# Will this change to a Trainium2 kernel pass its check?

The kernel runs 3 model parts in a row (gptneo, yuan, nllbd) on the 8 cores of one Trainium2 chip. It is written with Tile and Bass and kept as a source tree under src/, which a build step joins into one file. The check builds it, runs it in the instruction-level simulator with the race detector on, and compares the outputs with a reference. The source before the change passes.

## The change

~~~diff
--- a/src/common/arena.py
+++ b/src/common/arena.py
@@ -105,7 +105,7 @@
     "y_pn": (1, (128,), F32),
     **{f"y_sc{i}": (2 + i, (4, 4, 32), F32) for i in range(2)},
     **{f"y_mx{i}": ((0, 6)[i], (128,), F32) for i in range(2)},
-    **{f"y_y1{c}": (2 + c, (128,), F32) for c in range(2)},
+    **{f"y_y1{c}": ((2, 5)[c], (128,), F32) for c in range(2)},
     "n_u0": (0, (256,), F32),
     "n_u1": (4, (256,), F32),
     "n_mx": (0, (128,), F32),
--- a/src/nllbd/plan.py
+++ b/src/nllbd/plan.py
@@ -4,7 +4,7 @@
 SEMS += ["n_ht", "n_hida", "n_hidv", "n_dn", "n_dna", "n_dnv", "n_y2", "n_y2e"]
 SITES = ("a", "c", "m")
 SLOTS = [f"n_pay_{s}" for s in SITES] + ["n_mix_a", "n_mix_c", "n_parts", "n_y2_all"]
-MEM, W_CK, W_CV, W_QKV, W_CQ = 25, 26, 27, 32, 35
+MEM, W_CK, W_CV, W_QKV, W_CQ = 24, 25, 26, 31, 35
 W_O, W_UP, W_CO, W_DOWN = 36, 37, 38, 39
 WIDTH = {"a": 384, "c": 128, "m": 512}
 COL = {"a": 0, "c": 384, "m": 512}
--- a/src/schedule.py
+++ b/src/schedule.py
@@ -55,7 +55,6 @@
     warm.run(core, 3, "warm", core.mem["y_v1"][:, 0, :])
     output.run(core, 0)
     norms.send(core, 0, core.mem["y1_own"][:, 0:128], core.mem["y1_own"][:, 0:128])
-    output.run(core, 1)
 def decode(core):
     mem = core.mem
     w = mem["n_w_qkv"].rearrange("p r n -> p (r n)")[:, 0:512]
@@ -66,7 +65,7 @@
     attend.run(core, 0)
     prepare.row(core, 1, 0)
     prepare.row(core, 1, 1)
-    warm.run(core, 3, "warm", w)
+    output.run(core, 1)
     residual.add(core, 0)
     norms.send(core, 1, mem["n_x"], mem["n_x_bf"])
     residual.keep(core, 0)
--- a/src/yuan/output.py
+++ b/src/yuan/output.py
@@ -12,10 +12,10 @@
 def run(core, c):
     pe, dve, mem, sem = core.nc.tensor, core.nc.vector, core.mem, core.sem
     acc, mix, w = mem[f"y_y1{c}"], mem["y_mix"], mem["y_w_o"][:, :, c, :]
-    i = W_O + c
+    i = W_O[c]
     pe.wait_ge(sem[RING_NAMES[i % RING]], 16 * (i // RING + 1))
     pe.wait_ge(sem["y_soft"], 16)
-    pe.wait_ge(sem["n_meme"], 5)
+    pe.wait_ge(sem["n_ptv"], c)
     pe.wait_ge(sem["y_res"], 1)
     pe.matmul(acc, mem["ident"], mem["y0_res"][:, c, :], start=True, stop=False)
     pe.wait_ge(sem["y_mixes"], ARRIVED)
--- a/src/yuan/plan.py
+++ b/src/yuan/plan.py
@@ -2,7 +2,8 @@
 SEMS = ["y_kt", "y_kta", "y_ktv", "y_norm", "y_tp", "y_hTa", "y_hTv", "y_proj", "y_rot", "y_qkv", "y_q", "y_qe", "y_sn", "y_sc"]
 SEMS += ["y_qx", "y_soft", "y_exp", "y_dg", "y_pv", "y_pn", "y_mx", "y_mix", "y_out", "y_y1", "y_res"]
 SLOTS = ["y_mixes", "y_y1_all"]
-K0, W_QKV, K1, V0, W_O, SOURCES, V1 = 8, 12, 15, 19, 23, 25, 28
+K0, W_QKV, K1, V0, SOURCES, V1 = 8, 12, 15, 19, 24, 27
+W_O = (23, 34)
 BANKS = 32
 def cache(core, which, chunk):
     src = core.ins[f"yuan_{which}_past"][:, :, :, :].rearrange("(n l) h (s j) e -> (l h s) n (j e)", l=2, j=4)
@@ -19,5 +20,5 @@
     for c in range(2):
         cols = ins["yuan_w_o"][:, bass.ds(pid * 128 + 1024 * c, 128)].rearrange("(k p) n -> p k n", p=128)
         w_o.append((mem["y_w_o"][:, :, c, :], cols, [("y_proj", 2)]))
-    return k[:4] + w + k[4:] + v[:4] + w_o + sources + v[4:] + projections
+    return k[:4] + w + k[4:] + v[:4] + w_o[:1] + sources + v[4:] + projections[:3] + w_o[1:] + projections[3:]
 
~~~

## Review

The diff removes two calls from src/schedule.py and adds output.run(core, 1) inside decode. What is the full order of calls around both places, and what stands before and after the new position?

~~~text
$ cat -n src/schedule.py | sed -n '25,104p'
25	    down.run(core)
26	    reduce.send_parts(core)
27	    keys.transpose(core, range(0, 8))
28	    reduce.run(core)
29	    output.residual(core, pid)
30	    keys.transpose(core, range(8, 16))
31	    project.run(core)
32	    rotary.turn(core)
33	    rotary.flip(core)
34	    rotary.expand(core, 0)
35	    scores.new(core)
36	    for n in range(16, 32):
37	        scores.cached(core, 0, [2 * n - 32, 2 * n - 31])
38	        keys.transpose(core, [n])
39	    rotary.expand(core, 1)
40	    softmax.run(core, 0)
41	    scores.cached(core, 1, range(16))
42	    softmax.new_value(core, 0)
43	    sources.flip(core)
44	    scores.cached(core, 1, range(16, 32))
45	    sources.keys(core)
46	    sources.values(core)
47	    values.run(core, 0, range(4))
48	    softmax.run(core, 1)
49	    values.close(core, 0)
50	    softmax.new_value(core, 1)
51	    values.run(core, 1, range(4))
52	    values.close(core, 1)
53	    values.send(core)
54	    prepare.row(core, 0, 0)
55	    warm.run(core, 3, "warm", core.mem["y_v1"][:, 0, :])
56	    output.run(core, 0)
57	    norms.send(core, 0, core.mem["y1_own"][:, 0:128], core.mem["y1_own"][:, 0:128])
58	    output.run(core, 1)
59	def decode(core):
60	    mem = core.mem
61	    w = mem["n_w_qkv"].rearrange("p r n -> p (r n)")[:, 0:512]
62	    stream.issue(core, core.nc.scalar, nllbd.late(core, "a"), nllbd.W_O)
63	    prepare.row(core, 0, 1)
64	    norms.project(core, 0)
65	    attend.queries(core, 0)
66	    attend.run(core, 0)
67	    prepare.row(core, 1, 0)
68	    prepare.row(core, 1, 1)
69	    warm.run(core, 3, "warm", w)
70	    residual.add(core, 0)
71	    norms.send(core, 1, mem["n_x"], mem["n_x_bf"])
72	    residual.keep(core, 0)
73	    stream.issue(core, core.nc.scalar, nllbd.late(core, "c"), nllbd.W_CO)
74	    prepare.row(core, 2, 0)
75	    warm.run(core, 1, "warm", w)
76	    norms.project(core, 1)
77	    attend.queries(core, 1)
78	    attend.run(core, 1)
79	    prepare.row(core, 2, 1)
80	    warm.run(core, 1, "warm", w)
81	    residual.add(core, 1)
82	    norms.send(core, 2, mem["n_x"], mem["n_x_bf"])
83	    residual.keep(core, 1)
84	    warm.run(core, 10, "warm", w)
85	    norms.project(core, 2)
86	    output.spread(core)
87	    ffn.run(core)
88	    warm.run(core, 9, "n_rowp", w)
89	    ffn.reduce(core)
~~~

The order is shown: output.run(core, 1) moves from line 58 to the place of the warm.run at line 69, before residual.add(core, 0), and output.spread keeps its place, line 86 before the change. The diff changes waits in src/yuan/output.py. What does run wait for, write and increment, and what do residual and spread read?

~~~text
$ cat -n src/yuan/output.py | sed -n '1,70p'
1	import concourse.bass as bass
2	from src.common.exchange import ARRIVED, gather
3	from src.common.stream import RING, RING_NAMES
4	from src.yuan.plan import W_O
5	def residual(core, pid):
6	    pool, mem, sem = core.nc.gpsimd, core.mem, core.sem
7	    pool.wait_ge(sem["g_y0_all"], ARRIVED)
8	    y0 = mem["y0"].rearrange("p r f -> p (r f)")
9	    for c in range(2):
10	        i = pool.tensor_copy(mem["y0_res"][:, c, :], y0[:, bass.ds(pid * 128 + 1024 * c, 128)])
11	    i.then_inc(sem["y_res"], 1)
12	def run(core, c):
13	    pe, dve, mem, sem = core.nc.tensor, core.nc.vector, core.mem, core.sem
14	    acc, mix, w = mem[f"y_y1{c}"], mem["y_mix"], mem["y_w_o"][:, :, c, :]
15	    i = W_O + c
16	    pe.wait_ge(sem[RING_NAMES[i % RING]], 16 * (i // RING + 1))
17	    pe.wait_ge(sem["y_soft"], 16)
18	    pe.wait_ge(sem["n_meme"], 5)
19	    pe.wait_ge(sem["y_res"], 1)
20	    pe.matmul(acc, mem["ident"], mem["y0_res"][:, c, :], start=True, stop=False)
21	    pe.wait_ge(sem["y_mixes"], ARRIVED)
22	    for k in range(16):
23	        i = pe.matmul(acc, mix[:, k // 2, k % 2, :], w[:, k, :], start=False, stop=k == 15)
24	    i.then_inc(sem["y_out"], 1)
25	    dve.wait_ge(sem["y_out"], c + 1)
26	    dve.tensor_copy(mem["y1_own"][:, 128 * c : 128 * c + 128], acc).then_inc(sem["y_y1"], 1)
27	def spread(core):
28	    core.nc.gpsimd.wait_ge(core.sem["y_y1"], 2)
29	    gather(core, core.mem["y1"], core.mem["y1_own"], "y_y1_all", "sent", "R p f -> S p R f")
~~~

The schedule showed where the call moves, from before decode to between prepare.row(core, 1, 1) and residual.add(core, 0). The first hunk of the diff moves y_y11 from bank 3 to bank 5 in src/common/arena.py. Which tiles lie in banks 3 and 5, and at which shapes?

~~~text
$ cat -n src/common/arena.py | sed -n '76,150p'
76	    "y0_own": (R8 + 36 * KB, (256,), BF),
77	    "y_mix_own": (R8 + 36 * KB + 512, (2, 128), BF),
78	    "y1_own": (R8 + 37 * KB, (256,), BF),
79	    "y0_res": (R8 + 37 * KB + 512, (2, 128), BF),
80	    "x_own": (R8 + 38 * KB, (256,), BF),
81	    "vrow": (R8 + 38 * KB + 512, (128,), BF),
82	    "mask": (R8 + 38 * KB + 768, (128,), BF),
83	    "ident": (R8 + 39 * KB, (128,), BF),
84	    "ones": (R8 + 39 * KB + 256, (128,), BF),
85	    "cs": (R8 + 39 * KB + 512, (2, 64), BF),
86	    "vec": (R8 + 40 * KB, (96,), F32),
87	    "vec_bf": (R8 + 40 * KB + 384, (96,), BF),
88	    "small": (R8 + 40 * KB + 576, (40,), F32),
89	    "half": (R8 + 40 * KB + 736, (1,), F32),
90	    "gown": (R8 + 40 * KB + 768, (3,), F32),
91	}
92	SBUF = REGIONS | GPTNEO | YUAN | NLLBD | KEPT
93	PSUM = {
94	    "vec_p": (7, (96,), BF),
95	    "cs_p": (7, (128,), F32),
96	    **{f"t{i}": (i, (4, 128), BF) for i in range(4)},
97	    **{f"g_dn{i}": (i, (2, 256), F32) for i in range(4)},
98	    **{f"g_up{i}": (4 + i, (4, 128), F32) for i in range(2)},
99	    "g_y0": (6, (256,), F32),
100	    **{f"y_kt{i}": ((4, 5, 7)[i], (2, 512), BF) for i in range(3)},
101	    "y_qk": (6, (4, 2, 64), F32),
102	    "y_v": (0, (256,), F32),
103	    "y_tp": (1, (6, 128), BF),
104	    "y_sn": (1, (2, 128), F32),
105	    "y_pn": (1, (128,), F32),
106	    **{f"y_sc{i}": (2 + i, (4, 4, 32), F32) for i in range(2)},
107	    **{f"y_mx{i}": ((0, 6)[i], (128,), F32) for i in range(2)},
108	    **{f"y_y1{c}": (2 + c, (128,), F32) for c in range(2)},
109	    "n_u0": (0, (256,), F32),
110	    "n_u1": (4, (256,), F32),
111	    "n_mx": (0, (128,), F32),
112	    "n_payp": (1, (128,), BF),
113	    "n_qp": (1, (128,), BF),
114	    "n_kp": (5, (128,), BF),
115	    **{f"n_htp{c}": ((1, 5)[c], (2, 128), BF) for c in range(2)},
116	    **{f"n_sc{h}": (2 + h, (384,), F32) for h in range(2)},
117	    **{f"n_dn{h}": (2 + h, (512,), F32) for h in range(2)},
118	    **{f"n_pt{h}": (4 + h, (3, 128), BF) for h in range(2)},
119	    "n_rowp": (6, (512,), F32),
120	    **{f"n_memp{c}": ((4, 5, 7)[c], (8, 128), BF) for c in range(3)},
121	    "n_memk": (5, (384,), F32),
122	    "n_memv": (7, (3, 128), F32),
123	    "n_y": (7, (128,), F32),
124	    "warm": (5, (512,), F32),
125	}
~~~

Both results answered: before its first matmul, run(1) waits on a ring count, y_soft and y_res, and the diff swaps n_meme for n_ptv; bank 5 also holds y_kt1, n_kp, n_htp1, n_pt1, n_memp1, n_memk, warm and g_up1. The diff's n_ptv matches the name n_pt1, and decode calls attend.run just ahead. Who writes and reads n_pt1, what increments n_ptv, and what does PE do in attend?

~~~text
$ cat -n src/nllbd/attend.py | sed -n '1,80p'
1	from src.common.types import ACT, ALU, FREE
2	from src.common.exchange import gather
3	BLOCKS = (1, 3)
4	FLIPPED = (2, 1)
5	def queries(core, i):
6	    nc, mem, sem = core.nc, core.mem, core.sem
7	    pe, act, dve = nc.tensor, nc.scalar, nc.vector
8	    if i == 0:
9	        pe.wait_ge(sem["mask"], 2)
10	        for h in range(2):
11	            pe.matmul(mem[f"n_sc{h}"][:, :128], mem["ident"], mem["mask"], start=True, stop=False)
12	    pe.wait_ge(sem["n_post"], (2, 6)[i])
13	    for b, bank in ((0, "n_qp"), (1, "n_kp"))[: FLIPPED[i]]:
14	        pe.transpose(mem[bank], mem["n_out"][:, 128 * b : 128 * b + 128], mem["ident"]).then_inc(sem["n_flip"], 1)
15	    act.wait_ge(sem["n_flip"], 2 * i + 1)
16	    act.activation(mem["n_qT"], mem["n_qp"], ACT.Copy, scale=0.125).then_inc(sem["n_flipe"], 1)
17	    if i == 0:
18	        dve.wait_ge(sem["n_flip"], 2)
19	        dve.tensor_copy(mem["n_kT"], mem["n_kp"]).then_inc(sem["n_flipe"], 1)
20	def run(core, i):
21	    nc, mem, sem = core.nc, core.mem, core.sem
22	    pe, act, dve, pool = nc.tensor, nc.scalar, nc.vector, nc.gpsimd
23	    n, kT, small = 128 * BLOCKS[i], mem[("n_kT", "n_ckT")[i]], mem["small"]
24	    value = (lambda c: mem["n_out"][:, 256:384]) if i == 0 else (lambda c: mem["n_cv"][:, c, :])
25	    pe.wait_ge(sem["n_flipe"], (2, 3)[i])
26	    if i == 1:
27	        pe.wait_ge(sem["n_meme"], 5)
28	    for h in range(2):
29	        hs = slice(64 * h, 64 * h + 64)
30	        pe.matmul(mem[f"n_sc{h}"][:, :n], mem["n_qT"][hs, :], kT[hs, :], start=i == 1, stop=True).then_inc(sem["n_sc"], 1)
31	    for h in range(2):
32	        dve.wait_ge(sem["n_sc"], 2 * i + h + 1)
33	        dve.reduce_max(small[:, 32 + h : 33 + h], mem[f"n_sc{h}"][:, :n], FREE, negate=True).then_inc(sem["n_max"], 1)
34	    for h in range(2):
35	        act.wait_ge(sem["n_max"], 2 * i + h + 1)
36	        act.activation(mem["n_p"][:, h, :n], mem[f"n_sc{h}"][:, :n], ACT.Exp, bias=small[:, 32 + h : 33 + h], accum_out=small[:, 34 + h : 35 + h]).then_inc(sem["n_exp"], 1)
37	    for h in range(2):
38	        dve.wait_ge(sem["n_exp"], 2 * i + h + 1)
39	        dve.reciprocal(small[:, 36 + h : 37 + h], small[:, 34 + h : 35 + h]).then_inc(sem["n_prob"], 1)
40	        dve.wait_ge(sem["n_prob"], 4 * i + 2 * h + 1)
41	        dve.tensor_scalar(mem["n_pb"][:, h, :n], mem["n_p"][:, h, :n], small[:, 36 + h : 37 + h], None, ALU.mult).then_inc(sem["n_prob"], 1)
42	        pe.wait_ge(sem["n_prob"], 4 * i + 2 * h + 2)
43	        for c in range(BLOCKS[i]):
44	            x = pe.transpose(mem[f"n_pt{h}"][:, c, :], mem["n_pb"][:, h, 128 * c : 128 * c + 128], mem["ident"])
45	        x.then_inc(sem["n_pt"], 1)
46	    act.wait_ge(sem["n_pt"], 2 * i + 1)
47	    act.copy(mem["n_pT"][:, 0, : BLOCKS[i], :], mem["n_pt0"][:, : BLOCKS[i], :]).then_inc(sem["n_pte"], 1)
48	    dve.wait_ge(sem["n_pt"], 2 * i + 2)
49	    dve.tensor_copy(mem["n_pT"][:, 1, : BLOCKS[i], :], mem["n_pt1"][:, : BLOCKS[i], :]).then_inc(sem["n_ptv"], 1)
50	    pe.wait_ge(sem["n_post"], (4, 6)[i])
51	    for h in range(2):
52	        hs = slice(64 * h, 64 * h + 64)
53	        pe.wait_ge(sem[("n_pte", "n_ptv")[h]], i + 1)
54	        for c in range(BLOCKS[i]):
55	            x = pe.matmul(mem["n_mx"][hs, :], value(c)[:, hs], mem["n_pT"][:, h, c, :], start=c == 0, stop=c == BLOCKS[i] - 1)
56	    x.then_inc(sem["n_mix"], 1)
57	    act.wait_ge(sem["n_mix"], i + 1)
58	    if i == 1:
59	        act.wait_ge(sem["sent"], 96)
60	    act.copy(mem["n_mix_own"], mem["n_mx"]).then_inc(sem["n_mixe"], 1)
61	    pool.wait_ge(sem["n_mixe"], i + 1)
62	    gather(core, mem["n_mixes"], mem["n_mix_own"], ("n_mix_a", "n_mix_c")[i], "sent", "R p f -> S p R f")
~~~

In attend.run, DVE copies n_pt1 out and increments n_ptv (line 49), and PE waits n_ptv at i + 1 (line 53), so n_ptv >= 1 covers n_pt1's read for run(0). Decode has two prepare.row(core, 1, ...) calls before the new output.run(core, 1). Which bank do they use and who evacuates it, and who increments n_meme?

~~~text
$ cat -n src/nllbd/prepare.py | sed -n '1,75p'
1	from src.common.stream import RING, RING_NAMES
2	from src.common.vectors import ROWS, WIDTHS, first
3	from src.nllbd.plan import BIAS, COL, SITES, W_CQ, W_QKV, W_UP, WIDTH
4	VECTORS = [(f"nllbd_g_{s}", f"nllbd_b_{s}") for s in SITES]
5	def row(core, i, j):
6	    pe, act, mem, sem = core.nc.tensor, core.nc.scalar, core.mem, core.sem
7	    site = SITES[i]
8	    w, ps, cols = mem[("n_w_qkv", "n_w_cq", "n_w_up")[i]], mem["n_rowp"][:, : WIDTH[site]], slice(COL[site], COL[site] + WIDTH[site])
9	    for load in (range(W_QKV, W_QKV + 3), [W_CQ], [W_UP])[i]:
10	        pe.wait_ge(sem[RING_NAMES[load % RING]], 16 * (load // RING + 1))
11	    pe.wait_ge(sem["y_mix"], 2)
12	    pe.wait_ge(sem["n_rowe"], 2 * i + j)
13	    pe.wait_ge(sem["n_meme"], 5)
14	    at = first(ROWS, VECTORS[i][j])
15	    for r in range(8):
16	        vec = mem["vec_bf"][:, at + r : at + r + 1].to_broadcast([128, 128])
17	        x = pe.matmul(ps, vec, w[:, r, :], start=r == 0, stop=r == 7 and j == 0)
18	    if j == 1:
19	        b = first(WIDTHS, BIAS[site])
20	        x = pe.matmul(ps, mem["ones"][0:1, :], mem["brow"][0:1, b : b + WIDTH[site]], start=False, stop=True)
21	    x.then_inc(sem["n_rows"], 1)
22	    act.wait_ge(sem["n_rows"], 2 * i + j + 1)
23	    act.copy(mem["n_rows"][:, j, cols], ps).then_inc(sem["n_rowe"], 1)
~~~

Beyond those rows, bank 5 tiles named in src/common/arena.py need their writers, and the diff's semaphores need their full lists. Where across src are n_meme, n_ptv, y_y1, y_out, n_htp, n_memk, n_memp, warm and W_O used, including the users of the mask and y_w_o?

~~~text
$ grep -rnE 'n_meme|n_ptv|y_y1|"y_out"|n_htp|n_memk|n_memp|"warm"|"mask"|y_w_o|W_O' src
src/main.py:26:        cc.wait_inc(core.slot["y_y1_all"], exchange.ARRIVED, acquire=[mem["y1"]])
src/nllbd/norm.py:10:        eng.wait_ge(*((sem["y_y1"], 1) if i == 0 else (sem["n_xc"], 2 * i - (eng is pe))))
src/nllbd/sources.py:12:            x = pe.transpose(mem[f"n_memp{c}"][:, r, :], mem["n_mem"][:, c, r::8], mem["ident"])
src/nllbd/sources.py:15:        act.copy(mem["n_memT"][:, :, c, :], mem[f"n_memp{c}"]).then_inc(sem["n_meme"], 1)
src/nllbd/sources.py:19:    pe.wait_ge(sem["n_meme"], 3)
src/nllbd/sources.py:21:        pe.matmul(mem["n_memk"], mem["n_w_ck"][:, r, :], mem["n_memT"][:, r].rearrange("p c t -> p (c t)"), start=r == 0, stop=False)
src/nllbd/sources.py:23:    pe.matmul(mem["n_memk"], mem["brow"][0:1, at : at + 128], mem["ones"][0:1, 0:1].to_broadcast([1, 384]), start=False, stop=True).then_inc(sem["n_mem"], 1)
src/nllbd/sources.py:25:    act.copy(mem["n_ckT"], mem["n_memk"]).then_inc(sem["n_meme"], 1)
src/nllbd/sources.py:29:    pe.wait_ge(sem["n_meme"], 4)
src/nllbd/sources.py:37:    act.copy(mem["n_cv"], mem["n_memv"]).then_inc(sem["n_meme"], 1)
src/nllbd/plan.py:2:SEMS = ["n_rows", "n_rowe", "n_mem", "n_meme", "n_pay", "n_payt", "n_paye", "n_payc", "n_stat", "n_u", "n_post"]
src/nllbd/plan.py:3:SEMS += ["n_flip", "n_flipe", "n_sc", "n_max", "n_exp", "n_prob", "n_pt", "n_pte", "n_ptv", "n_mix", "n_mixe", "n_x", "n_xc", "n_xs"]
src/nllbd/plan.py:8:W_O, W_UP, W_CO, W_DOWN = 36, 37, 38, 39
src/nllbd/ffn.py:13:            x = pe.transpose(mem[f"n_htp{c}"][:, m, :], block, mem["ident"])
src/nllbd/ffn.py:16:    act.activation(mem["n_hidT"][:, 0:2, :], mem["n_htp0"], ACT.Relu).then_inc(sem["n_hida"], 1)
src/nllbd/ffn.py:18:    dve.tensor_scalar(mem["n_hidT"][:, 2:4, :], mem["n_htp1"], 0.0, None, ALU.max).then_inc(sem["n_hidv"], 1)
src/nllbd/prepare.py:13:    pe.wait_ge(sem["n_meme"], 5)
src/nllbd/attend.py:9:        pe.wait_ge(sem["mask"], 2)
src/nllbd/attend.py:11:            pe.matmul(mem[f"n_sc{h}"][:, :128], mem["ident"], mem["mask"], start=True, stop=False)
src/nllbd/attend.py:27:        pe.wait_ge(sem["n_meme"], 5)
src/nllbd/attend.py:49:    dve.tensor_copy(mem["n_pT"][:, 1, : BLOCKS[i], :], mem["n_pt1"][:, : BLOCKS[i], :]).then_inc(sem["n_ptv"], 1)
src/nllbd/attend.py:53:        pe.wait_ge(sem[("n_pte", "n_ptv")[h]], i + 1)
src/nllbd/residual.py:5:from src.nllbd.plan import W_CO, W_O
src/nllbd/residual.py:18:    load = (W_O, W_CO)[i]
src/schedule.py:55:    warm.run(core, 3, "warm", core.mem["y_v1"][:, 0, :])
src/schedule.py:62:    stream.issue(core, core.nc.scalar, nllbd.late(core, "a"), nllbd.W_O)
src/schedule.py:69:    warm.run(core, 3, "warm", w)
src/schedule.py:75:    warm.run(core, 1, "warm", w)
src/schedule.py:80:    warm.run(core, 1, "warm", w)
src/schedule.py:84:    warm.run(core, 10, "warm", w)
src/common/arena.py:13:    "y_w_o": (R3, (16, 2, 128), BF),
src/common/arena.py:82:    "mask": (R8 + 38 * KB + 768, (128,), BF),
src/common/arena.py:108:    **{f"y_y1{c}": (2 + c, (128,), F32) for c in range(2)},
src/common/arena.py:115:    **{f"n_htp{c}": ((1, 5)[c], (2, 128), BF) for c in range(2)},
src/common/arena.py:120:    **{f"n_memp{c}": ((4, 5, 7)[c], (8, 128), BF) for c in range(3)},
src/common/arena.py:121:    "n_memk": (5, (384,), F32),
src/common/arena.py:124:    "warm": (5, (512,), F32),
src/common/consts.py:2:NAMES = ["const", "mask", "zeros"]
src/common/consts.py:15:    pool.memset(mem["mask"], 0.0).then_inc(sem["mask"], 1)
src/common/consts.py:16:    pool.wait_ge(sem["mask"], 1)
(54 lines in all)
~~~

The rows use n_rowp (bank 6), copied out by ACT, and row waits n_meme >= 5 on PE at line 13, so row(0, 0) holds the wait the diff drops; act.copy at sources lines 15, 25 and 37 gives n_meme. The warm calls at schedule lines 75, 80 and 84 can write bank 5 after y_y11. What does warm.run wait for before it writes?

~~~text
$ cat -n src/common/warm.py | sed -n '1,20p'
1	def run(core, n, bank, data):
2	    pe, mem = core.nc.tensor, core.mem
3	    for _ in range(n):
4	        pe.matmul(mem[bank], mem["ident"], data, start=True, stop=True)
~~~

The grep pointed to src/nllbd/residual.py line 18, in add, which residual.add(core, 0) runs after the moved call and ahead of the next warm call. Which engine does residual.add use, what does PE wait for in it, and which ring loads does it read?

~~~text
$ cat -n src/nllbd/residual.py | sed -n '1,50p'
1	from src.common.exchange import ARRIVED
2	from src.common.stream import RING, RING_NAMES
3	from src.common.types import ALU
4	from src.common.vectors import WIDTHS, first
5	from src.nllbd.plan import W_CO, W_O
6	def add(core, i):
7	    nc, mem, sem = core.nc, core.mem, core.sem
8	    pe, act, dve = nc.tensor, nc.scalar, nc.vector
9	    acc, at = mem["n_y"], first(WIDTHS, ("nllbd_b_o", "nllbd_b_co")[i])
10	    pe.wait_ge(sem["n_xc"], 2 * i)
11	    pe.matmul(acc, mem["ones"][0:1, :], mem["brow"][0:1, at : at + 128], start=True, stop=False)
12	    if i == 0:
13	        pe.matmul(acc, mem["ident"], mem["y1_own"][:, 0:128], start=False, stop=False)
14	    else:
15	        pe.wait_ge(sem["n_x"], 1)
16	        pe.matmul(acc, mem["ident"], mem["n_x_bf"], start=False, stop=False)
17	        pe.matmul(acc, mem["ident"], mem["n_x_lo"], start=False, stop=False)
18	    load = (W_O, W_CO)[i]
19	    pe.wait_ge(sem[RING_NAMES[load % RING]], 16 * (load // RING + 1))
20	    pe.wait_ge(sem[("n_mix_a", "n_mix_c")[i]], ARRIVED)
21	    for r in range(8):
22	        x = pe.matmul(acc, mem["n_mixes"][:, r, :], mem[("n_w_o", "n_w_co")[i]][:, r, :], start=False, stop=r == 7)
23	    x.then_inc(sem["n_xs"], 1)
24	    act.wait_ge(sem["n_xs"], i + 1)
25	    act.copy(mem["n_x_bf"], acc).then_inc(sem["n_xc"], 1)
26	    dve.wait_ge(sem["n_xc"], 2 * i + 1)
27	    dve.tensor_copy(mem["n_x"], acc).then_inc(sem["n_xc"], 1)
28	def keep(core, i):
29	    dve, mem, sem = core.nc.vector, core.mem, core.sem
30	    dve.wait_ge(sem["n_xc"], 2 * i + 2)
31	    dve.tensor_tensor(mem["n_x_lo"], mem["n_x"], mem["n_x_bf"], ALU.subtract).then_inc(sem["n_x"], 1)
~~~

The grep pointed to src/nllbd/norm.py line 10, where an engine waits for y_y1 >= 1 or for n_xc. norms.send(core, 1) stands between the moved call and the warm call at schedule line 75, and norms.project(core, 1) follows that warm call. Which engines wait there, in what order, and does PE pass a wait on a DVE increment that follows the y_y11 copy?

~~~text
$ cat -n src/nllbd/norm.py | sed -n '1,60p'
1	from src.common.exchange import ARRIVED, gather
2	from src.common.types import ACT, ALU, F32
3	from src.nllbd.plan import COL, SITES, WIDTH
4	BEFORE = (3, 5, 7)
5	def send(core, i, x, x_bf):
6	    nc, mem, sem = core.nc, core.mem, core.sem
7	    pe, act, dve, pool = nc.tensor, nc.scalar, nc.vector, nc.gpsimd
8	    pay = mem["n_pay"]
9	    for eng in (pe, dve):
10	        eng.wait_ge(*((sem["y_y1"], 1) if i == 0 else (sem["n_xc"], 2 * i - (eng is pe))))
11	    for eng in (act, dve):
12	        eng.wait_ge(sem["sent"], 16 * BEFORE[i])
13	    pe.transpose(mem["n_payp"], x_bf, mem["ident"]).then_inc(sem["n_payt"], 1)
14	    act.wait_ge(sem["gown"], 1)
15	    act.wait_ge(sem["n_payt"], i + 1)
16	    act.activation(pay[:, 0:128], mem["n_payp"], ACT.Copy, scale=mem["gown"][:, i : i + 1]).then_inc(sem["n_paye"], 1)
17	    dve.bn_stats(pay.bitcast(F32)[:, 64:70], x).then_inc(sem["n_pay"], 1)
18	    pool.wait_ge(sem["n_paye"], i + 1)
19	    pool.wait_ge(sem["n_pay"], i + 1)
20	    gather(core, mem["n_got"].bitcast(F32), pay.bitcast(F32), f"n_pay_{SITES[i]}", "sent", "R p f -> S p R f")
21	PIECES = (((0, 256), (256, 384)), ((0, 128),), ((0, 256), (256, 512)))
22	POSTS = (0, 4, 6, 10)
23	US = (0, 2, 3)
24	def project(core, i):
25	    nc, mem, sem = core.nc, core.mem, core.sem
26	    pe, dve, pool = nc.tensor, nc.vector, nc.gpsimd
27	    site = SITES[i]
28	    got, small, u, z = mem["n_got"], mem["small"], (mem["n_u0"], mem["n_u1"]), mem["n_z"]
29	    w, rows = mem[("n_w_qkv", "n_w_cq", "n_w_up")[i]], mem["n_rows"][:, :, COL[site] : COL[site] + WIDTH[site]]
30	    dve.wait_ge(sem[f"n_pay_{site}"], ARRIVED)
31	    dve.bn_aggr(small[:, 16:18], got.bitcast(F32)[:, :, 64:70]).then_inc(sem["n_stat"], 1)
32	    dve.wait_ge(sem["n_stat"], 3 * i + 1)
33	    dve.tensor_scalar(small[:, 18:19], small[:, 17:18], 1e-5, None, ALU.add).then_inc(sem["n_stat"], 1)
34	    pool.wait_ge(sem["n_stat"], 3 * i + 2)
35	    pool.tensor_tensor(small[:, 19:20], small[:, 18:19], mem["half"], ALU.pow).then_inc(sem["n_stat"], 1)
36	    pe.wait_ge(sem[f"n_pay_{site}"], ARRIVED)
37	    dve.wait_ge(sem["n_rowe"], 2 * i + 2)
38	    for j, (a, b) in enumerate(PIECES[i]):
39	        at = POSTS[i] + 2 * j
40	        for r in range(8):
41	            x = pe.matmul(u[j][:, : b - a], got[:, r, 0:128], w[:, r, a:b], start=r == 0, stop=r == 7)
42	        x.then_inc(sem["n_u"], 1)
43	        dve.wait_ge(sem["n_u"], US[i] + j + 1)
44	        dve.scalar_tensor_tensor(z[:, a:b], rows[:, 0, a:b], small[:, 16:17], u[j][:, : b - a], ALU.mult, ALU.subtract, reverse1=True).then_inc(sem["n_post"], 1)
45	        dve.wait_ge(sem["n_post"], at + 1)
46	        dve.wait_ge(sem["n_stat"], 3 * i + 3)
47	        dve.scalar_tensor_tensor(mem["n_out"][:, a:b], z[:, a:b], small[:, 19:20], rows[:, 1, a:b], ALU.mult, ALU.add).then_inc(sem["n_post"], 1)
~~~

warm.run has no wait. send(1) has PE wait n_xc >= 2 * 1 - 1 = 1, ACT's increment at residual line 25, and row(2, 0) waits n_rowe, given by ACT; none of these is DVE's y_y11 copy. What waits does the issue of the W_UP ring load, which PE waits for in row(2, 0), carry, and is y_w_o's memory reused?

~~~text
$ cat -n src/nllbd/plan.py | sed -n '1,60p'
1	from src.common.exchange import ARRIVED
2	SEMS = ["n_rows", "n_rowe", "n_mem", "n_meme", "n_pay", "n_payt", "n_paye", "n_payc", "n_stat", "n_u", "n_post"]
3	SEMS += ["n_flip", "n_flipe", "n_sc", "n_max", "n_exp", "n_prob", "n_pt", "n_pte", "n_ptv", "n_mix", "n_mixe", "n_x", "n_xc", "n_xs"]
4	SEMS += ["n_ht", "n_hida", "n_hidv", "n_dn", "n_dna", "n_dnv", "n_y2", "n_y2e"]
5	SITES = ("a", "c", "m")
6	SLOTS = [f"n_pay_{s}" for s in SITES] + ["n_mix_a", "n_mix_c", "n_parts", "n_y2_all"]
7	MEM, W_CK, W_CV, W_QKV, W_CQ = 25, 26, 27, 32, 35
8	W_O, W_UP, W_CO, W_DOWN = 36, 37, 38, 39
9	WIDTH = {"a": 384, "c": 128, "m": 512}
10	COL = {"a": 0, "c": 384, "m": 512}
11	BIAS = {"a": "nllbd_b_q", "c": "nllbd_b_cq", "m": "nllbd_b_up"}
12	def rows(core, n):
13	    return core.ins["nllbd_w_" + n][:, :].rearrange("(r p) n -> p r n", p=128)
14	def sources(core):
15	    w = [(core.mem["n_w_" + n], core.ins["nllbd_w_" + n][:, :].rearrange("(p r) n -> p r n", p=128), [("y_proj", 2)]) for n in ("ck", "cv")]
16	    return [(core.mem["n_mem"], core.ins["nllbd_mem"][:, :].rearrange("(c p) d -> p c d", p=128), [("y_qkv", 2)]), *w]
17	def projections(core):
18	    w = core.mem["n_w_qkv"]
19	    loads = [(w[:, :, 128 * i : 128 * i + 128], rows(core, n), []) for i, n in enumerate("qkv")]
20	    return loads + [(core.mem["n_w_cq"], rows(core, "cq"), [("y_mixes", ARRIVED)])]
21	def late(core, site):
22	    return [(core.mem["n_w_" + n], rows(core, n), [(f"n_pay_{site}", ARRIVED)]) for n in {"a": ("o", "up"), "c": ("co", "down")}[site]]
~~~

The ring waits in output, prepare and residual all use RING and RING_NAMES from src/common/stream.py, and the diff renumbers loads. How does stream.issue order a load against earlier ones of its ring semaphore, on which engine, and with which waits?

~~~text
$ cat -n src/common/stream.py | sed -n '1,50p'
1	RING = 8
2	RING_NAMES = [f"ring{i}" for i in range(RING)]
3	def issue(core, queue, loads, first):
4	    for i, (dst, src, credits) in enumerate(loads, first):
5	        if i >= RING:
6	            queue.wait_ge(core.sem[RING_NAMES[i % RING]], 16 * (i // RING))
7	        for name, value in credits:
8	            queue.wait_ge(core.sem[name], value)
9	        queue.dma_start(dst, src).then_inc(core.sem[RING_NAMES[i % RING]], 16)
~~~

The grep shows y_w_o at R3 in src/common/arena.py line 13, outside the part read. For the load that moves, the memory counts: which tiles lie at R3 beside y_w_o, and where do the weights of the late loads lie?

~~~text
$ cat -n src/common/arena.py | sed -n '1,75p'
1	from src.common.types import BF, F32
2	KB = 1024
3	R1, R2, R3, R4, R5, R6, R7, R8 = (k * KB for k in (0, 32, 64, 88, 120, 152, 160, 162))
4	TOP = 204 * KB
5	REGIONS = {
6	    "g_w_up": (R1, (16, 1024), BF),
7	    "g_w_down": (R2, (8, 2048), BF),
8	    "y_k0": (R4, (32, 512), BF),
9	    "y_w_qkv": (R3, (16, 3, 256), BF),
10	    "y_k1": (R1, (32, 512), BF),
11	    "y_v0": (R2, (32, 512), BF),
12	    "y_v1": (R5, (32, 512), BF),
13	    "y_w_o": (R3, (16, 2, 128), BF),
14	    "n_w_qkv": (R3 + 8 * KB, (8, 384), BF),
15	    **{f"n_w_{n}": (R3 + k * KB, (8, 128), BF) for n, k in (("o", 14), ("ck", 16), ("cv", 18), ("cq", 20), ("co", 22))},
16	    "n_w_up": (R4, (8, 512), BF),
17	    "n_w_down": (R4 + 8 * KB, (4, 1024), BF),
18	    "n_memT": (R4 + 22 * KB, (8, 3, 128), BF),
19	    "y_qx": (R6, (32, 128), BF),
20	    "y_px": (R7, (2, 32, 4, 4), BF),
21	}
22	GPTNEO = {
23	    "g_x": (R8, (2048,), BF),
24	    "g_xn": (R8 + 4 * KB, (2048,), BF),
25	    "g_hT": (R8 + 8 * KB, (16, 128), BF),
26	    "g_hidT": (R8 + 12 * KB, (8, 128), BF),
27	    "g_part": (R8 + 14 * KB, (8, 256), BF),
28	    "g_got": (R8 + 18 * KB, (8, 256), BF),
29	}
30	YUAN = {
31	    "y_y0T": (R8, (16, 128), BF),
32	    "y_t1": (R8 + 4 * KB, (4, 2, 64), F32),
33	    "y_t2": (R8 + 6 * KB, (4, 2, 64), F32),
34	    "y_qkv": (R8 + 8 * KB, (6, 128), BF),
35	    "y_qm": (R8 + 9 * KB + 512, (2, 128), BF),
36	    "y_km": (R8 + 10 * KB, (2, 128), BF),
37	    "y_vT": (R8 + 10 * KB + 512, (2, 128), BF),
38	    "y_diag": (R8 + 11 * KB, (128,), BF),
39	    "y_pv": (R8 + 14 * KB, (2, 128), F32),
40	    "y_s": (R8 + 12 * KB, (132,), F32),
41	    "y_p": (R8 + 12 * KB + 544, (132,), F32),
42	    "y_pb": (R8 + 13 * KB + 128, (128,), BF),
43	    "y_pt": (R8 + 13 * KB + 384, (4, 32), BF),
44	    "y_sq": (R8 + 14 * KB, (2048,), BF),
45	    "y_mix": (R8 + 18 * KB, (8, 2, 128), BF),
46	}
47	NLLBD = {
48	    "n_mem": (R8, (3, 1024), BF),
49	    "n_rows": (R1, (2, 1024), F32),
50	    "n_z": (R1 + 8 * KB, (512,), F32),
51	    "n_out": (R1 + 10 * KB, (512,), BF),
52	    "n_got": (R1 + 11 * KB, (8, 140), BF),
53	    "n_mixes": (R1 + 14 * KB, (8, 128), BF),
54	    "n_p": (R1 + 16 * KB, (2, 384), BF),
55	    "n_pb": (R1 + 19 * KB, (2, 384), BF),
56	    "n_pT": (R1 + 21 * KB, (2, 3, 128), BF),
57	    "n_part": (R1 + 23 * KB, (8, 128), BF),
58	    "n_parts": (R1 + 25 * KB, (8, 128), BF),
59	    "y2": (R1 + 27 * KB, (8, 128), BF),
60	    "n_hidT": (R1 + 29 * KB, (4, 128), BF),
61	    "n_x": (R1 + 30 * KB, (128,), F32),
62	    "n_x_bf": (R1 + 30 * KB + 512, (128,), BF),
63	    "n_x_lo": (R1 + 30 * KB + 768, (128,), BF),
64	    "n_y2_own": (R1 + 31 * KB, (128,), BF),
65	    "n_qT": (R1 + 31 * KB + 256, (128,), BF),
66	    "n_kT": (R1 + 31 * KB + 512, (128,), BF),
67	    "n_mix_own": (R1 + 31 * KB + 768, (128,), BF),
68	    "n_pay": (R4 + 28 * KB, (140,), BF),
69	    "n_ckT": (R4 + 29 * KB, (384,), BF),
70	    "n_cv": (R4 + 30 * KB, (3, 128), BF),
71	}
72	KEPT = {
73	    "y0": (R8 + 22 * KB, (8, 256), BF),
74	    "y1": (R8 + 26 * KB, (8, 256), BF),
75	    "brow": (R8 + 30 * KB, (3072,), BF),
~~~

stream.issue waits for the ring's earlier load and the listed credits, and W_UP lists only n_pay_a, so it orders nothing after the y_y11 copy. y_w_o spans R3 to R3 + 8 KB (16 * 2 * 128 * 2 bytes), where n_w_qkv begins; y_w_qkv also starts at R3, and the w_o load carries the credit y_proj >= 2. Does the check report the warm write at line 75 against DVE's read of y_y11?

## Verdict

1. The change puts y_y11 in bank 5 instead of 3, moves output.run(core, 1) behind attend.run(core, 0) in place of a warm call, and loads its weights later.
2. Loads: w_o[0] 23, sources 24 to 26, V1 27 to 30, QKV 31 to 33, w_o[1] 34, cq 35, which match the new constants. y_w_o ends at R3 + 8 KB, where n_w_qkv begins. Closed.
3. The dropped n_meme wait is still made by PE in prepare.row line 13, ahead of output.run(core, 0). Closed.
4. Before the matmul: n_pt1 in bank 5 is copied by DVE, which gives n_ptv (attend line 49), and PE waits for 1. Closed.
5. y_y10 in bank 2: PE waits y_y1 >= 1 in norms.send(0), before queries writes n_sc0. Closed.
6. After the matmul: DVE reads y_y11 (output line 26) and gives y_y1. Before the change that read was in bank 3, which warm does not touch. Now warm.run at schedule line 75 writes all of bank 5 with no wait. PE's waits between are n_xc >= 1 from ACT (residual line 25; norm line 10 subtracts one for PE), n_mix_a, the W_O and W_UP loads (credit n_pay_a), n_rowe from ACT, y_mix and n_meme. None follows the DVE copy; y_y1 >= 2 is waited for by Pool only, in spread. This weighs most: the write and the read are unordered, although the copy likely ends early in time. The race detector likely reports a data race.

Forecast: data race.

## The check

~~~text
tile_stack_gptneo_yuan_nllbd.py: 33 modules, 1069 lines
E   concourse.bass_interp.WorkerRaceCondition: Worker process crashed during simulation: 1 (exit code 1), 3 (exit code 1), 4 (exit code 1), 5 (exit code 1), 6 (exit code 1), 7 (exit code 1), 8 (exit code 1)
E   Worker 1 raised bass_rust.PsumBankConflict: PSUM bank conflict (core 0): PE WRITE(bank5) and the earlier DVE READ(bank5) both use PSUM bank 5, partitions 0-31, and nothing orders them: the earlier instruction is DVE instruction #122 and engine PE is only synchronized with DVE instructions through #121. Two engines may not access one 2048-byte PSUM bank within the same 32-partition quadrant at the same time, reads included and whether or not their bytes overlap (here partitions 0-127 on DVE and 0-127 on PE): the bank is one single-ported RAM per partition and the hardware does not arbitrate. On trn2 the NEFF runs to completion and NRT reports TRAINIUM_NC_ERROR_TYPE_PSUM_COLLISION (NRT_EXEC_COMPLETED_WITH_ERR, code 1004), a colliding read can return corrupted data and a colliding Activation or DVE write is mostly dropped; measured for every pairing of a PE write, an Activation read or write and a DVE read or write in one block, clean across quadrants and across banks. Order the two with a semaphore wait, or put them on different banks. (neuron-cc's scheduler fences such pairs, in a
E   Prior Instruction I-1786 : DVE TensorCopy wait:S[y_out]>=2 out=[dt.bfloat16@timed_kernel/y1_own_1604_set+128:[[256, 128], [1, 128]]] in=[dt.float32@bank5_set:[[512, 128], [1, 128]]]  update:S[y_y1]++1 layer=timed_kernel
E   Current Instruction I-1843 :  PE Matmult out=[dt.float32@bank5_set:[[512, 128], [1, 512]]] in=[dt.bfloat16@timed_kernel/n_w_qkv_149_set:[[3072, 128], [1, 512]], dt.bfloat16@timed_kernel/ident_221_set:[[128, 128], [1, 128]]] start_tensor_calc=True stop_tensor_calc=True tile_size=(128, 128) tile_position=(0, 0)  layer=timed_kernel
E   Prior READ AP: PhysicalAccessPattern(ap=[[512, 128], [1, 128]], offset=0, dtype=dt.float32, dynamic_ap_info=None, memref='bank5', memsetref='bank5_set', shape_register=None, bass_ap=None)
E   Current WRITE AP: PhysicalAccessPattern(ap=[[512, 128], [1, 512]], offset=0, dtype=dt.float32, dynamic_ap_info=None, memref='bank5', memsetref='bank5_set', shape_register=None, bass_ap=None)
E   Prior Instruction Traceback:
E     File "test_sim_stack_gptneo_yuan_nllbd.py", line 1161, in test_tile_stack_gptneo_yuan_nllbd
E       _rtest()
E     File "test_sim_stack_gptneo_yuan_nllbd.py", line 867, in test_tile_stack_gptneo_yuan_nllbd
E       _ret = tile_stack_gptneo_yuan_nllbd_kernel(tc, ins, outs)
E     File "src/main.py:24, in tile_stack_gptneo_yuan_nllbd_kernel
E       schedule__decode(core)
E     File "src/schedule.py:68, in schedule__decode
E       yuan_output__run(core, 1)
E     File "src/yuan/output.py:26, in yuan_output__run
E       dve.tensor_copy(mem["y1_own"][:, 128 * c : 128 * c + 128], acc).then_inc(sem["y_y1"], 1)
E   Current Instruction Traceback:
E     File "test_sim_stack_gptneo_yuan_nllbd.py", line 1161, in test_tile_stack_gptneo_yuan_nllbd
E       _rtest()
E     File "test_sim_stack_gptneo_yuan_nllbd.py", line 867, in test_tile_stack_gptneo_yuan_nllbd
E       _ret = tile_stack_gptneo_yuan_nllbd_kernel(tc, ins, outs)
E     File "src/main.py:24, in tile_stack_gptneo_yuan_nllbd_kernel
E       schedule__decode(core)
E     File "src/schedule.py:74, in schedule__decode
E       common_warm__run(core, 1, "warm", w)
E     File "src/common/warm.py:4, in common_warm__run
E       pe.matmul(mem[bank], mem["ident"], data, start=True, stop=True)
E   (The other workers' errors are in this exception's `raised`, and on stderr.)
1 failed
~~~

## Finding the cause

The check answered: PE's warm matmul at schedule line 74 collides in bank 5 with DVE's y_y11 copy at output line 26, and PE is ordered only through DVE instruction #121, the copy being #122. Does one PE wait for y_y1 >= 2, set ahead of that warm call, order the pair and let the check pass?

The message names a PE write and an earlier DVE read of PSUM bank 5 on core 0 that nothing orders: the copy of y_y11 into y1_own (src/yuan/output.py:26, called from src/schedule.py:68) and the warm matmul (src/common/warm.py:4, called from src/schedule.py:74). The hunk in src/common/arena.py moved y_y11 from bank 3 to bank 5, where the tile warm lies. DVE increments y_y1 to 2 after the copy, but PE does not wait for that value: norms.send(1) lets PE go on at n_xc >= 1, which ACT gives in residual.add line 25, prepare.row(2, 0) waits for n_rowe from ACT, and the W_UP load carries the credit n_pay_a. PE can therefore reach the warm matmul while DVE's read is unordered with it.

~~~diff
--- a/src/schedule.py
+++ b/src/schedule.py
@@ -71,6 +71,7 @@
     residual.keep(core, 0)
     stream.issue(core, core.nc.scalar, nllbd.late(core, "c"), nllbd.W_CO)
     prepare.row(core, 2, 0)
+    core.nc.tensor.wait_ge(core.sem["y_y1"], 2)
     warm.run(core, 1, "warm", w)
     norms.project(core, 1)
     attend.queries(core, 1)
~~~

The check likely passes: PE holds the warm matmul until DVE has copied y_y11, and the copy depends on y_out >= 2, which PE gave earlier, so no cycle arises. Bank 5, the late output.run(core, 1) and the load order stay as the change set them.

~~~text
tile_stack_gptneo_yuan_nllbd.py: 33 modules, 1070 lines
Relative error of output 0 in the simulator: 2.730e-03
Relative error of output 1 in the simulator: 3.998e-03
Relative error of output 2 in the simulator: 6.328e-03
1 passed
~~~

## Why

The change moved y_y11 from bank 3 to bank 5, where warm lies, and moved output.run(core, 1) into decode. DVE copies y_y11 out at src/yuan/output.py line 26; the next warm matmul on PE writes the whole bank at src/common/warm.py line 4 without a wait. The failing run reported this pair as PsumBankConflict, with PE synchronized only through DVE instruction #121 and the copy being #122. The check passed once PE waited for y_y1 >= 2 after prepare.row(core, 2, 0). No run tried the bank move and the later call separately.

To carry away: y_y11 and the warm matmuls passed in separate banks before the change, failed in bank 5 without a PE wait for the copy's increment, and passed there with it.

Read before the verdict: src/schedule.py:25-104, src/yuan/output.py:1-70, src/common/arena.py:76-150, src/nllbd/attend.py:1-80, src/nllbd/prepare.py:1-75, src/common/warm.py:1-20, src/nllbd/residual.py:1-50, src/nllbd/norm.py:1-60, src/nllbd/plan.py:1-60, src/common/stream.py:1-50, src/common/arena.py:1-75.
